# Will this change to a Trainium2 kernel pass its check?

The kernel runs 3 model parts in a row (bertb, ebf, cerebras) on the 8 cores of one Trainium2 chip. It is written with Tile and Bass and kept as a source tree under src/, which a build step joins into one file. The check builds it, runs it in the instruction-level simulator with the race detector on, and compares the outputs with a reference. The source before the change passes.

## The change

~~~diff
--- a/src/bertb/ffn.py
+++ b/src/bertb/ffn.py
@@ -68,7 +68,7 @@
         self.there["x1T", i] = (norms.turn0, norms.turn1)[i](k, y, self.there["normed", i])
         self.free[2] = self.there["x1T", i][0]
         if i:
-            pad(k, 4, 30)
+            pad(k, 4, 60)
             self.free |= dict.fromkeys((3, 4, 5), (k.s.att["ex"], ATT["ex"]))
             self.free[0] = self.there["normed", 1][1]
     def up(self, i, h):
@@ -112,11 +112,11 @@
             op = accumulate(k.nc, halves(k, i, DOWN[i])[b], [(t["hidT"][:, h, COLS[i]], part)], start=False, stop=h == 23)
         if h == 23 or (i == 0 and h % 6 == 5):
             y.up("pe", op)
-    def run(self, late_pads, following):
+    def run(self, late_pads, ebf):
         k, y, self.late_pads = self.k, self.y, late_pads
         for step, i, h in FLOW[3:]:
-            if step == "next":
-                following()
+            if step in ebf:
+                ebf[step]()
             elif step in ("project", "turn"):
                 getattr(self, step)(i)
             else:
--- a/src/bertb/plan.py
+++ b/src/bertb/plan.py
@@ -43,8 +43,8 @@
     return hid | A.table(arena, A.WORK, A.END, first + over_xs + ffn)
 PROJECT_AT = 23
 TURN_AT, UP_AT = 16, 20
-NEXT_AT = 18
-BESIDE = 12
+NEXT_AT, KEYS_AT = 13, 20
+BESIDE = 4
 def flow():
     out = [("vec", 1, 0), ("project", 1, 0), ("turn", 1, 0)]
     up0 = [("up", 0, h) for h in range(24)]
@@ -55,12 +55,12 @@
         if x >= UP_AT:
             out += up0[(x - UP_AT) * BESIDE // (48 - UP_AT) : (x - UP_AT + 1) * BESIDE // (48 - UP_AT)]
     for h in range(24):
-        out += [("next", 0, 0)] * (h == NEXT_AT) + up0[BESIDE + h : BESIDE + h + 1] + [("down", 0, h)]
+        out += [("next", 0, 0)] * (h == NEXT_AT) + [("keys", 0, 0)] * (h == KEYS_AT) + up0[BESIDE + h : BESIDE + h + 1] + [("down", 0, h)]
     return out
 def raises(step, tile, h):
     if step == "down":
         return int(h % 24 == 23 if tile else h % 6 == 5)
-    return {"vec": 3, "project": 1 + tile, "turn": 2, "next": 2, "up": 1}[step]
+    return {"vec": 3, "project": 1 + tile, "turn": 2, "next": 2, "keys": 8, "up": 1}[step]
 PE_PROJECT, PE_ATTEND, PE_VEC = 1, 18, 21
 FLOW, AFTER = flow(), {}
 PE_END = PE_VEC
--- a/src/cerebras/mlp.py
+++ b/src/cerebras/mlp.py
@@ -21,10 +21,10 @@
     norm.rstd(nc, s, dve + 1, stat, 128, base, EPS, t["par"])
     nc.vector.wait_ge(s.pool, pool + 1)
     rows, src = t["xhat4"][:, i, :].rearrange("p (r c) -> p r c", r=8), t["row_all"][:, :, i, 0:COLS]
-    nc.vector.tensor_scalar(rows[:, 0:4], src[:, 0:4], col(norm.MEAN), col(norm.RSTD), ALU.subtract, ALU.mult).then_inc(s.dve, 1)
+    nc.vector.tensor_scalar(rows[:, 0:5], src[:, 0:5], col(norm.MEAN), col(norm.RSTD), ALU.subtract, ALU.mult).then_inc(s.dve, 1)
     norm.shift_op(nc, s, pool + 1, stat, 128, base)
     nc.scalar.wait_ge(s.pool, pool + 2)
-    norm.normalize(nc, s, rows[:, 4:8], src[:, 4:8], stat, 128, base)
+    norm.normalize(nc, s, rows[:, 5:8], src[:, 5:8], stat, 128, base)
 def turn(k, n, i):
     nc, s, t = k.nc, k.s, k.t
     gain, bias = cols(t["vec"], column("cerebras_g_m"), 12), cols(t["vec"], column("cerebras_b_m"), 12)
--- a/src/ebf/norm_in.py
+++ b/src/ebf/norm_in.py
@@ -9,8 +9,8 @@
     norm.stats(nc, s, y.n.dve, halves(x), t["stat"], LOC, 16, EPS, t["par"])
     norm.apply(nc, s, y.n.dve + 4, y.n.pool + 1, t["xhat"][:], x, t["stat"], LOC, 16)
     y.add(dve=5, pool=1)
-    y.wait(nc.tensor, y.at("dve"), y.at("act"))
-    transpose.to_psum(nc, s, k.arena, t["xhat"], t["ident"], LOC, (0, 1))
+    y.wait(nc.tensor, y.at("dve"))
+    transpose.to_psum(nc, s, k.arena, t["xhat"], t["ident"], LOC, (6, 7))
     y.add(pe=2)
     nc.vector.wait_ge(s.pe, y.n.pe - 1)
     nc.scalar.wait_ge(s.pe, y.n.pe)
@@ -18,8 +18,8 @@
     for out, g, b in (("haT", "ebf_g_a", "ebf_b_a"), ("hgT", "ebf_g_g", "ebf_b_g")):
         outs = [t[out][:, c, :] for c in range(6)]
         gain, bias = cols(t["vec"], column(g), 6), cols(t["vec"], column(b), 6)
-        transpose.out_dve(nc, s, k.arena, outs, gain, bias, LOC, 0)
-        transpose.out_act(nc, s, k.arena, outs, gain, bias, LOC, 1)
+        transpose.out_dve(nc, s, k.arena, outs, gain, bias, LOC, 6)
+        transpose.out_act(nc, s, k.arena, outs, gain, bias, LOC, 7)
         y.add(dve=3, act=3)
         marks.append((y.at("dve"), y.at("act")))
     return marks
--- a/src/ebf/plan.py
+++ b/src/ebf/plan.py
@@ -10,8 +10,7 @@
         out += [("product", 2 * p - 2)] * (p > 0) + [("score", p + 1)] * (p < 5) + [("turn", 2 * p)]
         out += local[p : p + 1] + [("product", 2 * p - 1)] * (p > 0) + [("turn", 2 * p + 1)]
     return out + [("product", 10), ("product", 11)]
-PE_KEYS = before.PE_END
-PE_GATE = PE_KEYS + 8
+PE_GATE = before.PE_END
 PE_QUERIES = PE_GATE + 27
 PE_ATTEND = PE_QUERIES + 6
 ATTEND = attend_flow()
@@ -49,8 +48,8 @@
             ("key_all", [128, 8, 6, OWN], BF16, 35648),
             ("value_all", [128, 6, D], BF16, 44864),
             ("xhat", [LOC, D], BF16, 54080),
-            ("haT", [128, 6, LOC], BF16, 55616),
-            ("hgT", [128, 6, LOC], BF16, 57056),
+            ("haT", [128, 6, LOC], BF16, 64320),
+            ("hgT", [128, 6, LOC], BF16, 65760),
             ("key_own", [128, 6, OWN], BF16, 58496),
             ("value_own", [OWN, D], BF16, 59648),
             ("qT", [128, 6, 128], BF16, 61184),
@@ -77,10 +76,10 @@
     part = lambda b, done, *own: Unit(f"ebf_in{b}", [128, 6, D], by_chunks(w("in", D * b, D * b + D), 3), PE_GATE + done, *own)
     values, attended = before.PE_VEC, before.AFTER["turn", 1, 0]
     out = [
-        Unit("ebf_k", [128, 6, D], by_chunks(w("k", 0, D), 3), PE_KEYS + 7),
+        Unit("ebf_k", [128, 6, D], by_chunks(w("k", 0, D), 3), before.AFTER["keys", 0, 0] - 2),
         part(2, 6, (A.WORK + 15392, values)),
         part(3, 12, (A.WORK + 24608, values)),
-        Unit("ebf_v", [128, 6, D], by_chunks(w("v", 0, D), 3), PE_GATE, (A.WORK + 4608, attended)),
+        Unit("ebf_v", [128, 6, D], by_chunks(w("v", 0, D), 3), before.AFTER["keys", 0, 0], (A.WORK + 4608, attended)),
         bias(0), part(0, 19), part(1, 26),
         Unit("ebf_q", [128, 6, D], by_chunks(w("q", 0, D), 3), PE_ATTEND),
         bias(1),
--- a/src/ebf/project.py
+++ b/src/ebf/project.py
@@ -4,10 +4,10 @@
 from src.common.vec import column
 from src.ebf.config import LOC, OWN, own
 from src.ebf.plan import B_V
-def keys_values(k, y, turned):
+def keys_values(k, y, turned, left):
     nc, s, t = k.nc, k.s, k.t
     stream.arrived(nc.tensor, s, k.u["ebf_k"])
-    y.wait(nc.tensor, *turned)
+    y.wait(nc.tensor, *turned, y.at("act"))
     keys = []
     for m in range(6):
         keys.append(key(k, y, m, keys[m - 2] if m >= 2 else None))
@@ -19,7 +19,7 @@
             y.wait(nc.tensor, y.up("dve", op))
     stream.arrived(nc.tensor, s, k.u["ebf_v"])
     nc.tensor.wait_ge(s.first["row1"], 48)
-    y.wait(nc.tensor, y.at("pool"))
+    y.wait(nc.tensor, y.at("pool"), *left)
     return keys[4:], [value(k, y, b) for b in range(2)]
 def key(k, y, m, free):
     nc, t = k.nc, k.t
--- a/src/schedule.py
+++ b/src/schedule.py
@@ -79,12 +79,15 @@
     stream.load(nc, s, units[2:upto])
     nc.sync.wait_ge(s.keys, exchange.ARRIVED)
     stream.load(nc, s, units[upto:])
-    marks = []
-    def following():
+    turned = []
+    def norms_of_tile1():
         y.n = taps.select(k, norms.norm_m1(k, y.n, [bertb_plan.AFTER["down", 1, x] for x in (23, 47)]))
-        marks.extend(norm_in.emit(k, y))
-    flow.run(x1_pads, following)
-    return y, marks
+        turned.extend(norm_in.emit(k, y))
+    def keys():
+        ebf_project.send(k, y, *ebf_project.keys_values(k, y, *turned))
+        turned.append(y.n.dve)
+    flow.run(x1_pads, {"next": norms_of_tile1, "keys": keys})
+    return y, turned[-1]
 def early_loads(k, pid):
     early = [u for u in k.u.values() if not u.after]
     step = lambda lo, hi: stream.load(k.nc, k.s, early[lo:hi])
@@ -101,10 +104,7 @@
     step(8, 10)
     k.nc.sync.wait_ge(k.s.rx["mix0a"], 16)
     step(10, 11)
-def ebf(k, y, normed, pid):
-    keys, values = ebf_project.keys_values(k, y, normed[0])
-    ready = y.n.dve
-    ebf_project.send(k, y, keys, values)
+def ebf(k, y, ready, pid):
     n = y.n
     n = norms.norm_m0(k, n, bertb_plan.PE_END)
     normed = n.dve
~~~

## Review

The diff moves haT and hgT to offsets 64320 and 65760 in src/ebf/plan.py and removes PE_KEYS. Which tiles lie at those offsets in the table around that hunk, and which base do they use?

~~~text
$ cat -n src/ebf/plan.py | sed -n '1,80p'
1	from concourse import bass
2	from src.bertb import plan as before
3	from src.common import arena as A
4	from src.common.stream import Unit, by_chunks
5	from src.common.types import BF16, F32
6	from src.ebf.config import D, LOC, MID, OWN
7	def attend_flow():
8	    out, local = [("score", 0), ("taps", 0)], [("taps", 1), ("taps", 2), ("project", 0), ("project", 1)]
9	    for p in range(6):
10	        out += [("product", 2 * p - 2)] * (p > 0) + [("score", p + 1)] * (p < 5) + [("turn", 2 * p)]
11	        out += local[p : p + 1] + [("product", 2 * p - 1)] * (p > 0) + [("turn", 2 * p + 1)]
12	    return out + [("product", 10), ("product", 11)]
13	PE_KEYS = before.PE_END
14	PE_GATE = PE_KEYS + 8
15	PE_QUERIES = PE_GATE + 27
16	PE_ATTEND = PE_QUERIES + 6
17	ATTEND = attend_flow()
18	AFTER = {step: PE_ATTEND + i + 1 for i, step in enumerate(ATTEND)}
19	PE_PROJECT = PE_ATTEND + len(ATTEND)
20	PE_MERGE = PE_PROJECT + 8
21	PE_NORM_M = PE_MERGE + 5
22	PE_UP = PE_NORM_M + 2
23	PE_DOWN = PE_UP + 13
24	PE_HAND = PE_DOWN + 2
25	PE_END = PE_HAND + 1
26	B_V, B_MERGE, B_DOWN = 0, 768, 1536
27	PB = 1552
28	def tensors(arena):
29	    diagonals = A.table(arena, A.DIAG, A.WORK, [("dg7", [128, 12, 7, 128], BF16, 0), ("dg3", [128, 12, 3, 128], BF16, 21504)])
30	    return diagonals | A.table(
31	        arena, A.WORK, A.END,
32	        [
33	            ("rows1", [128, 2304], BF16, 0),
34	            ("mixn", [128, D], BF16, 4608),
35	            ("mixT1", [128, 6, LOC], BF16, 6144),
36	            ("aT", [128, 12, LOC], BF16, 9632),
37	            ("uT", [128, 12, LOC], BF16, 12512),
38	            ("cT", [128, 12, LOC], BF16, 15392),
39	            ("sq", [128, 12, LOC], BF16, 18272),
40	            ("mean_g", [128, LOC], F32, 21152),
41	            ("var_g", [LOC, 2], F32, 21632),
42	            ("diag_g", [LOC, LOC], F32, 27840),
43	            ("gated", [128, 12, MID], BF16, 22112),
44	            ("pairT", [128, 12, MID], BF16, 24576),
45	            ("mT", [128, 12, 128], BF16, 15392),
46	            ("ones_f", [128, 128], F32, 74592),
47	            ("prob", [128, 2, D], BF16, 29344),
48	            ("probT", [128, 2, 6, 128], BF16, 32416),
49	            ("key_all", [128, 8, 6, OWN], BF16, 35648),
50	            ("value_all", [128, 6, D], BF16, 44864),
51	            ("xhat", [LOC, D], BF16, 54080),
52	            ("haT", [128, 6, LOC], BF16, 55616),
53	            ("hgT", [128, 6, LOC], BF16, 57056),
54	            ("key_own", [128, 6, OWN], BF16, 58496),
55	            ("value_own", [OWN, D], BF16, 59648),
56	            ("qT", [128, 6, 128], BF16, 61184),
57	            ("x2", [OWN, D], BF16, 65792),
58	            ("xhat2", [OWN, D], BF16, 67328),
59	            ("h2T", [128, 6, OWN], BF16, 68864),
60	            ("hid1T", [128, 12, 128], BF16, 18464),
61	            ("y1", [OWN, D], BF16, 61184),
62	            ("hand_all", [128, 2, D], BF16, 62720),
63	            ("max_sum", [LOC, 24], F32, 28320),
64	            ("biased", [LOC, 2, D], F32, 62720),
65	            ("sel", [LOC, 128], BF16, 74336),
66	            ("ha_own", [128, 6, 128], BF16, 68672),
67	            ("xhat3", [32, D], BF16, 54080),
68	        ],
69	    )
70	def units(ins, pbpad, pid):
71	    w = lambda name, c0, c1: ins[f"ebf_w_{name}"][:, c0:c1].rearrange("(k p) n -> p k n", p=128)
72	    rows = lambda name, r0, r1: ins[f"ebf_w_{name}"][r0:r1, :].rearrange("(k p) n -> p k n", p=128)
73	    def bias(b):
74	        window = lambda q, r, n: bass.AP(pbpad, pid * -32 + (224 + 256 * q + r + 6 * b * PB), [[1, n], [PB, 6], [1, D]])
75	        parts = [(slice(40 * q + r, 40 * q + r + n), window(q, r, n)) for q in range(3) for r, n in ((0, 32), (32, 8))]
76	        return Unit(f"ebf_bias{b}", [LOC, 6, D], parts, AFTER[(("score", 3), ("turn", 11))[b]])
77	    part = lambda b, done, *own: Unit(f"ebf_in{b}", [128, 6, D], by_chunks(w("in", D * b, D * b + D), 3), PE_GATE + done, *own)
78	    values, attended = before.PE_VEC, before.AFTER["turn", 1, 0]
79	    out = [
80	        Unit("ebf_k", [128, 6, D], by_chunks(w("k", 0, D), 3), PE_KEYS + 7),
~~~

The diff places haT at 64320 and hgT at 65760, inside the range that biased (62720, F32, two rows of D) and x2 (65792) also name; the unit lines past 80 were not reached. The diff also edits src/bertb/plan.py: which bertb tiles occupy A.WORK while the earlier steps run, and how are the counts formed?

~~~text
$ cat -n src/bertb/plan.py | sed -n '1,80p'
1	from concourse import bass
2	from src.bertb.config import D, HALF, LOC, SEG0, T, WIDE
3	from src.common import arena as A
4	from src.common.stream import Unit, by_chunks
5	from src.common.types import BF16, F32
6	PAD = T + 8
7	def tensors(arena):
8	    first = [
9	        ("xs", [128, 10, D], BF16, 0),
10	        ("xT", [128, 6, PAD], BF16, 15360),
11	        ("wkqv", [128, 3, 6, 192], BF16, 30816),
12	        ("ka", [128, T], BF16, 42336),
13	        ("kb", [128, T], BF16, 44896),
14	        ("qa", [128, T], BF16, 47456),
15	        ("qbn", [64, PAD], BF16, 50016),
16	        ("qb", [128, 8 * HALF], BF16, 52608),
17	        ("vab", [128, 10, 2, 128], BF16, 54080),
18	        ("recv", [128, 8, WIDE], BF16, 59200),
19	        ("rows0", [128, 2112], BF16, 62272),
20	        ("own", [120, 2, D], BF16, 67136),
21	        ("gm_bm", [120, 2, D], BF16, 70208),
22	        ("pm", [128, 12], F32, 73280),
23	        ("bkq", [128, 3], F32, 73376),
24	        ("y0a", [128, 384], BF16, 73568),
25	        ("y0b", [120, D], BF16, 75104),
26	    ]
27	    over_xs = [
28	        ("pt", [128, 4, 512], BF16, 0),
29	        ("mixa", [64, PAD - SEG0 + 4], BF16, 4096),
30	        ("send", [128, 8, LOC], BF16, 6688),
31	        ("rinv", [64, 512], F32, 9632),
32	        ("nm", [128, 8, 128], BF16, 11712),
33	    ]
34	    ffn = [
35	        ("zhat1", [120, D], BF16, 13824),
36	        ("gm_bm0", [128, 2, 384], BF16, 33856),
37	        ("x1T", [128, 6, WIDE], BF16, 55616),
38	        ("tmp1", [120, D], F32, 57920),
39	        ("tmp0", [128, 384], F32, 62752),
40	        ("zhat0", [128, 384], BF16, 67136),
41	    ]
42	    hid = A.table(arena, A.DIAG, A.WORK, [("hidT", [128, 24, WIDE], BF16, 21504)])
43	    return hid | A.table(arena, A.WORK, A.END, first + over_xs + ffn)
44	PROJECT_AT = 23
45	TURN_AT, UP_AT = 16, 20
46	NEXT_AT = 18
47	BESIDE = 12
48	def flow():
49	    out = [("vec", 1, 0), ("project", 1, 0), ("turn", 1, 0)]
50	    up0 = [("up", 0, h) for h in range(24)]
51	    for h in range(24):
52	        out += [("project", 0, 0)] * (h == PROJECT_AT) + [("up", 1, h)]
53	    for x in range(48):
54	        out += [("turn", 0, 0)] * (x == TURN_AT) + [("down", 1, x)]
55	        if x >= UP_AT:
56	            out += up0[(x - UP_AT) * BESIDE // (48 - UP_AT) : (x - UP_AT + 1) * BESIDE // (48 - UP_AT)]
57	    for h in range(24):
58	        out += [("next", 0, 0)] * (h == NEXT_AT) + up0[BESIDE + h : BESIDE + h + 1] + [("down", 0, h)]
59	    return out
60	def raises(step, tile, h):
61	    if step == "down":
62	        return int(h % 24 == 23 if tile else h % 6 == 5)
63	    return {"vec": 3, "project": 1 + tile, "turn": 2, "next": 2, "up": 1}[step]
64	PE_PROJECT, PE_ATTEND, PE_VEC = 1, 18, 21
65	FLOW, AFTER = flow(), {}
66	PE_END = PE_VEC
67	for item in FLOW:
68	    PE_END += raises(*item)
69	    AFTER[item] = PE_END
70	ATT = {"sc": 48, "mx": 48, "nm": 16, "rw": 16, "rc": 5, "st": 50, "ex": 50, "av": 50, "mv": 5}
71	B_KQV, B_O, B_DOWN = 0, 576, 1344
72	def units(ins):
73	    wo, up, down = ins["bertb_w_o"], ins["bertb_w_up"], ins["bertb_w_down"]
74	    lo, hi = slice(0, 64), slice(64, 128)
75	    out = []
76	    for h in range(2):
77	        a = bass.AP(wo, 128 * h * D, [[D, 64], [192 * D, 4], [1, D]])
78	        b = bass.AP(wo, 64 * D, [[D, 64], [192 * D, 4], [1, D]])
79	        out.append(Unit(f"bertb_wo{h}", [128, 4, D], [(lo, a), (hi, b)], AFTER["project", 0, 0]))
80	    for b in range(4):
~~~

The printed lines give the tiles and the counts, but stop within the units: x1T starts at 55616 and ends before 57920, rows0 (128 by 2112 in BF16, from 62272) ends at 66496, and zhat0 starts at 67136, so the new haT and hgT share bytes with rows0 and zhat0; B_DOWN is 1344, inside those bytes. Steps "up" of tile 0 now run to h 19. Which instructions of src/bertb/ffn.py read rows0, and which banks are used?

~~~text
$ cat -n src/bertb/ffn.py | sed -n '1,80p'
1	from src.bertb import norms
2	from src.bertb.config import LOC, WIDE
3	from src.bertb.plan import AFTER, ATT, B_DOWN, B_O, FLOW, PE_END
4	from src.common import hidden, stream, vec
5	from src.common.mm import accumulate, cols, pad, pair
6	from src.common.types import ACT
7	from src.common.vec import column
8	from src.ebf import taps
9	COLS = (slice(0, 64), slice(64, WIDE))
10	TOKENS = (slice(0, 64), slice(64, LOC))
11	PROJECT, UP, DOWN = (1, 0), ((3, 5, 0, 2), (3, 4, 5, 0)), (4, 6)
12	EARLY = 6
13	def halves(k, i, bank):
14	    if i:
15	        return [pair(k.arena, bank, 128)[:, b] for b in range(2)]
16	    return [k.arena.bank(bank, 64, 384, row0=64 * b) for b in range(2)]
17	def pads(k, y):
18	    y.wait(k.nc.gpsimd, y.at("pool"))
19	    for name in ("recv", "hidT"):
20	        y.up("pool", k.nc.gpsimd.memset(k.t[name][:, :, LOC:], 0.0))
21	def late_pads(k, y):
22	    y.wait(k.nc.gpsimd, (k.s.pe, AFTER["turn", 1, 0]))
23	    return [y.up("pool", k.nc.gpsimd.memset(ap, 0.0)) for ap in (k.t["x1T"][:, :, LOC:], k.t["rows1"][:])]
24	class Flow:
25	    def __init__(self, k, y, pads):
26	        self.k, self.y, self.pads, self.free, self.there, self.bias = k, y, pads, {}, {}, cols(k.t["vec"], column("bertb_b_up"), 24)
27	    def beside(self):
28	        k, y = self.k, self.y
29	        out = {35: [self.vec], 37: [lambda: self.residual(1)], 42: [lambda: self.project(1)]}
30	        for c in range(EARLY):
31	            out.setdefault(36 + c, []).append(lambda c=c: taps.gate(k, y, c, c + 1))
32	        return out
33	    def vec(self):
34	        k, y = self.k, self.y
35	        k.nc.tensor.wait_ge(k.s.att["mx"], ATT["mx"])
36	        y.n = vec.transpose(k.nc, k.s, y.n, k.arena, k.t["vec_rows"], k.t["ident"], k.t["vec"], 2)
37	        self.free[2] = y.at("dve")
38	        taps.query_bias(k, y)
39	    def residual(self, i):
40	        k, t = self.k, self.k.t
41	        k.nc.tensor.wait_ge(k.s.first["own"], 64)
42	        k.nc.tensor.wait_ge(k.s.first["rows0"], 32)
43	        rows, m = ((64, 64), (120, 128))[i]
44	        for b, ps in enumerate(halves(k, i, PROJECT[i])):
45	            accumulate(k.nc, ps, [(t["ident"][0:rows, 0:m], t["own"][0:rows, i, 384 * b : 384 * b + 384])], stop=False)
46	        for b, ps in enumerate(halves(k, i, PROJECT[i])):
47	            accumulate(k.nc, ps, [(t["ones"][:, 0:m], t["rows0"][:, B_O + 384 * b : B_O + 384 * b + 384])], start=False, stop=False)
48	    def project(self, i):
49	        k, y, t = self.k, self.y, self.k.t
50	        wo = [k.u[f"bertb_wo{h}"] for h in range(2)]
51	        if i:
52	            for w in wo:
53	                stream.arrived(k.nc.tensor, k.s, w)
54	            y.wait(k.nc.tensor, self.pads)
55	        else:
56	            self.residual(0)
57	        for sem in (("mix0b", "mix0c"), ("mix0a",))[i]:
58	            k.nc.tensor.wait_ge(k.s.rx[sem], 16)
59	        marks, ps = [], halves(k, i, PROJECT[i])
60	        for r, b in [(r, b) for b in range(2) for r in range(8)] if i else [(r, b) for r in range(8) for b in range(2)]:
61	            w = wo[r % 2].tensor[:, r // 2, 384 * b : 384 * b + 384]
62	            op = accumulate(k.nc, ps[b], [(t["recv"][:, r, COLS[i]], w)], start=False, stop=r == 7)
63	            if r == 7 and (i or b):
64	                marks.append(y.up("pe", op))
65	        self.there["normed", i] = norms.norm_a1(k, y, marks) if i else norms.norm_a0(k, y)
66	    def turn(self, i):
67	        k, y = self.k, self.y
68	        self.there["x1T", i] = (norms.turn0, norms.turn1)[i](k, y, self.there["normed", i])
69	        self.free[2] = self.there["x1T", i][0]
70	        if i:
71	            pad(k, 4, 30)
72	            self.free |= dict.fromkeys((3, 4, 5), (k.s.att["ex"], ATT["ex"]))
73	            self.free[0] = self.there["normed", 1][1]
74	    def up(self, i, h):
75	        k, y, t = self.k, self.y, self.k.t
76	        w = k.u[f"bertb_up{h // 6}"]
77	        if h == 0:
78	            y.wait(k.nc.tensor, *self.there["x1T", i])
79	        if i and h % 6 == 0:
80	            stream.arrived(k.nc.tensor, k.s, w)
~~~

Line 46 to 47 of src/bertb/ffn.py read only the B_O columns in residual, and line 11 gives DOWN banks 4 and 6 and UP banks 3, 5, 0, 2 for tile 0; the reader of B_DOWN, the rest of up and all of down were not in those lines. Where is the DOWN bias read, and what bank wait does each up of tile 0 carry up to h 23?

~~~text
$ cat -n src/bertb/ffn.py | sed -n '74,130p'
74	    def up(self, i, h):
75	        k, y, t = self.k, self.y, self.k.t
76	        w = k.u[f"bertb_up{h // 6}"]
77	        if h == 0:
78	            y.wait(k.nc.tensor, *self.there["x1T", i])
79	        if i and h % 6 == 0:
80	            stream.arrived(k.nc.tensor, k.s, w)
81	        bank = UP[i][h % 4]
82	        ps = k.arena.bank(bank, 128, (64, 120)[i])
83	        weights = lambda c: w.tensor[:, c, 128 * (h % 6) : 128 * (h % 6) + 128]
84	        pairs = [(weights(c), t["x1T"][:, c, TOKENS[i]]) for c in range(6)]
85	        hidden.chunk(k, ps, pairs, self.free[bank], y.n.pe + 1, t["hidT"][:, h, TOKENS[i]], ACT.Gelu_apprx_tanh, self.bias[h])
86	        y.add(pe=1, act=1)
87	        self.free[bank] = self.there["hid", i, h] = y.at("act")
88	    def down_bias(self, i):
89	        k, t = self.k, self.k.t
90	        m = (64, 128)[i]
91	        if i:
92	            k.nc.tensor.wait_ge(k.s.att["mv"], ATT["mv"])
93	            self.y.wait(k.nc.tensor, self.late_pads)
94	        else:
95	            self.y.wait(k.nc.tensor, self.free[DOWN[0]])
96	        for b, ps in enumerate(halves(k, i, DOWN[i])):
97	            accumulate(k.nc, ps, [(t["ones"][:, 0:m], t["rows0"][:, B_DOWN + 384 * b : B_DOWN + 384 * b + 384])], stop=False)
98	        for c in range(3):
99	            for b, ps in enumerate(halves(k, i, DOWN[i])):
100	                accumulate(k.nc, ps[:, 128 * c : 128 * c + 128], [(t["x1T"][:, 3 * b + c, COLS[i]], t["ident"][:])], start=False, stop=False)
101	    def down(self, i, h):
102	        k, y, t = self.k, self.y, self.k.t
103	        if h == 0:
104	            self.down_bias(i)
105	        each, h = ([h // 24] if i else [0, 1]), h % 24
106	        w = k.u[f"bertb_down{h // 6}"]
107	        if each == [0] and h % 6 == 0:
108	            stream.arrived(k.nc.tensor, k.s, w)
109	        y.wait(k.nc.tensor, self.there["hid", i, h])
110	        for b in each:
111	            part = w.tensor[:, h % 6, 384 * b : 384 * b + 384]
112	            op = accumulate(k.nc, halves(k, i, DOWN[i])[b], [(t["hidT"][:, h, COLS[i]], part)], start=False, stop=h == 23)
113	        if h == 23 or (i == 0 and h % 6 == 5):
114	            y.up("pe", op)
115	    def run(self, late_pads, following):
116	        k, y, self.late_pads = self.k, self.y, late_pads
117	        for step, i, h in FLOW[3:]:
118	            if step == "next":
119	                following()
120	            elif step in ("project", "turn"):
121	                getattr(self, step)(i)
122	            else:
123	                getattr(self, step)(i, h)
124	            if (step, i, h) == ("up", 1, 12):
125	                taps.gate(k, y, EARLY, 12)
126	        assert y.n.pe == PE_END
~~~

The diff puts the step next in front of later up steps, adds the step keys at h 20, behind the last up step, and makes keys_values take the argument left. From the hunk in src/ebf/project.py: which PSUM banks do key and value use, which marks do they wait for, and who evacuates them?

~~~text
$ cat -n src/ebf/project.py | sed -n '1,75p'
1	from src.common import exchange, stream
2	from src.common.mm import accumulate, cols, pair
3	from src.common.types import ACT, ALU
4	from src.common.vec import column
5	from src.ebf.config import LOC, OWN, own
6	from src.ebf.plan import B_V
7	def keys_values(k, y, turned):
8	    nc, s, t = k.nc, k.s, k.t
9	    stream.arrived(nc.tensor, s, k.u["ebf_k"])
10	    y.wait(nc.tensor, *turned)
11	    keys = []
12	    for m in range(6):
13	        keys.append(key(k, y, m, keys[m - 2] if m >= 2 else None))
14	        if m == 0:
15	            y.wait(nc.vector, *turned)
16	            for g in range(3):
17	                src = t["haT"][:, :, 40 * g + 4 : 40 * g + 36].rearrange("p c (i a) -> p c a i", a=2)
18	                op = nc.vector.tensor_copy(t["ha_own"][:, :, 32 * g : 32 * g + 32].rearrange("p c (a i) -> p c a i", a=2), src)
19	            y.wait(nc.tensor, y.up("dve", op))
20	    stream.arrived(nc.tensor, s, k.u["ebf_v"])
21	    nc.tensor.wait_ge(s.first["row1"], 48)
22	    y.wait(nc.tensor, y.at("pool"))
23	    return keys[4:], [value(k, y, b) for b in range(2)]
24	def key(k, y, m, free):
25	    nc, t = k.nc, k.t
26	    bias = cols(t["vec"], column("ebf_b_k"), 6)[m]
27	    ps, w, dst = k.arena.bank(2 + m % 2, 128, OWN), k.u["ebf_k"].tensor, t["key_own"][:, m, :]
28	    there = y.up("pe", accumulate(nc, ps, [(w[:, c, 128 * m : 128 * m + 128], own(t["haT"][:, c, :])) for c in range(6)], after=free))
29	    y.wait(nc.scalar if m % 2 else nc.vector, there)
30	    if m % 2:
31	        return y.up("act", nc.scalar.activation(out=dst, in_=ps, func=ACT.Identity, bias=bias))
32	    return y.up("dve", nc.vector.tensor_scalar(dst, ps, bias, None, ALU.add))
33	def value(k, y, b):
34	    nc, t = k.nc, k.t
35	    ps, part = pair(k.arena, 6, 128)[:, b], slice(384 * b, 384 * b + 384)
36	    accumulate(nc, ps, [(t["ones"][:, 0:128], t["rows1"][:, B_V + 384 * b : B_V + 384 * b + 384])], stop=False)
37	    there = y.up("pe", accumulate(nc, ps, [(t["ha_own"][:, c, :], k.u["ebf_v"].tensor[:, c, part]) for c in range(6)], start=False))
38	    dst, src = t["value_own"][:, part], pair(k.arena, 6, OWN)[:, b]
39	    y.wait(nc.scalar if b else nc.vector, there)
40	    return y.up("act", nc.scalar.copy(dst, src)) if b else y.up("dve", nc.vector.tensor_copy(dst, src))
41	def send(k, y, keys, values):
42	    nc, t = k.nc, k.t
43	    nc.gpsimd.wait_ge(k.s.tx, 48)
44	    exchange.granted(k, "kv_free")
45	    y.wait(nc.gpsimd, *keys)
46	    to, mine = t["key_all"][:].rearrange("p r m q -> p r (m q)"), t["key_own"][:].rearrange("p m q -> p (m q)")
47	    exchange.gather(k, to, mine, "key", "R p f -> S p R f", k.s.keys)
48	    y.wait(nc.gpsimd, *values)
49	    exchange.gather(k, t["value_all"][:], t["value_own"][:], "val", "R (g i) f -> S (R i) g f", g=6)
50	def queries(k, n):
51	    nc, s, t = k.nc, k.s, k.t
52	    w = k.u["ebf_q"]
53	    stream.arrived(nc.tensor, s, w)
54	    bias = cols(t["vec"], column("ebf_b_q"), 6)
55	    for m in range(6):
56	        ps, free = k.arena.bank(6 + m % 2, 128, LOC), (s.act, n.act + m - 1) if m >= 2 else None
57	        accumulate(nc, ps, [(w.tensor[:, c, 128 * m : 128 * m + 128], t["haT"][:, c, :]) for c in range(6)], after=free).then_inc(s.pe, 1)
58	        nc.scalar.wait_ge(s.pe, n.pe + m + 1)
59	        nc.scalar.activation(out=t["qT"][:, m, 0:LOC], in_=ps[:, ::-1], func=ACT.Identity, bias=bias[m], scale=0.125).then_inc(s.act, 1)
60	    return n._replace(pe=n.pe + 6, act=n.act + 6)
~~~

The listing of ffn.py shows down_bias reading rows0 and x1T ahead of each tile's down steps. In project.py key uses banks 2 and 3 and value banks 6 and 7; the diff puts the keys behind the current act count and the values behind left, the hgT marks. Open: hgT (65760 plus 6 by 120 by 2 bytes, if LOC is 120) against zhat0 at 67136 and against biased, and tmp1 against key_own. Where in src are these tiles and haT and hgT read or written?

~~~text
$ grep -rnE '"(zhat0|zhat1|tmp0|tmp1|haT|hgT|biased|x2|rows0|y0a|y0b|own|kv_free|hand_all|gm_bm)"|kv_free|^LOC|^D, |WIDE.*=|zhat\{|tmp\{' src
src/ebf/config.py:5:LOC = 3 * WIN
src/ebf/norm_in.py:7:    x = t["y0b"][:]
src/ebf/norm_in.py:18:    for out, g, b in (("haT", "ebf_g_a", "ebf_b_a"), ("hgT", "ebf_g_g", "ebf_b_g")):
src/ebf/hand.py:15:    exchange.gather(k, k.t["hand_all"][:], k.t["xhat3"][:], "hand", "R (a i) f -> S (R i) a f", a=2)
src/ebf/mlp.py:13:    nc.scalar.copy(halves(t["x2"][:]), x).then_inc(s.act, 1)
src/ebf/mlp.py:47:        accumulate(nc, ps, [(t["ident"][0:OWN, :], t["x2"][:, part])], stop=False)
src/ebf/project.py:17:                src = t["haT"][:, :, 40 * g + 4 : 40 * g + 36].rearrange("p c (i a) -> p c a i", a=2)
src/ebf/project.py:28:    there = y.up("pe", accumulate(nc, ps, [(w[:, c, 128 * m : 128 * m + 128], own(t["haT"][:, c, :])) for c in range(6)], after=free))
src/ebf/project.py:44:    exchange.granted(k, "kv_free")
src/ebf/project.py:57:        accumulate(nc, ps, [(w.tensor[:, c, 128 * m : 128 * m + 128], t["haT"][:, c, :]) for c in range(6)], after=free).then_inc(s.pe, 1)
src/ebf/merge.py:50:        accumulate(nc, ps, [(t["sel"][:], t["y0b"][:, part])], stop=False)
src/ebf/gate.py:26:        pairs, pe = [(weights(c), t["hgT"][:, c, :]) for c in range(6)], n.pe + i + 1 + (i >= SUM_AT) + (i >= VAR_AT)
src/ebf/plan.py:52:            ("haT", [128, 6, LOC], BF16, 55616),
src/ebf/plan.py:53:            ("hgT", [128, 6, LOC], BF16, 57056),
src/ebf/plan.py:57:            ("x2", [OWN, D], BF16, 65792),
src/ebf/plan.py:62:            ("hand_all", [128, 2, D], BF16, 62720),
src/ebf/plan.py:64:            ("biased", [LOC, 2, D], F32, 62720),
src/ebf/attend.py:16:            y.wait(k.nc.tensor, self.done["biased", 2 * pair - 1])
src/ebf/attend.py:32:        out, least, scores = t["biased"][:, h % 2, :], t["max_sum"][:, h : h + 1], self.scores(h)[0:LOC]
src/ebf/attend.py:33:        self.done["biased", h] = y.up("dve", softmax.biased_neg_max(k.nc, out, least, scores, unit.tensor[:, h % 6, :], MOST))
src/ebf/attend.py:36:        y.wait(k.nc.scalar, self.done["biased", h], *([self.done["turn", h - 2]] if h >= 2 else [self.rows]))
src/ebf/attend.py:38:        self.done["exp", h] = y.up("act", softmax.exponential_of_negated(k.nc, t["prob"][0:LOC, h % 2, :], t["biased"][:, h % 2, :], neg, total))
src/schedule.py:70:    exchange.grant(k, "kv_free", pe=bertb_plan.AFTER["turn", 1, 0])
src/common/consts.py:32:    nc.vector.memset(t["rows0"][:], 0.0).then_inc(s.dve, 1)
src/common/sems.py:18:RX = ("mix0a", "mix0b", "mix0c", "key", "val", "hand", "seg2", "mix2a", "mix2b", "row2a", "row2b", "sum2a", "sum2b", "out0", "out1", "out2a", "out2b", "kv_free", "hand_free", "cer_free")
src/common/sems.py:19:FIRST = ("pid", "wk", "wq", "wv", "x0", "x1", "x2", "x3", "x4", "vec", "row", "rows0", "xpad", "own", "bcast", "bcast0", "pbpad", "row1", "row2", "vec2", "xs2")
src/cerebras/project.py:23:            op = nc.tensor.transpose(k.arena.bank16(7 * a, 128, 128, 128 * c), t["hand_all"][:, a, 128 * c : 128 * c + 128], t["ident"][:])
src/cerebras/plan.py:14:FROM_BEFORE = ("ident", "ones", "vec", "par", "bit", "stat", "hand_all", "rows2", "bqk2")
src/bertb/config.py:11:LOC = 64 + SEGS * WIN
src/bertb/config.py:13:WIDE = 64 + 128
src/bertb/output.py:5:    y0a, y0b, out = k.t["y0a"], k.t["y0b"], k.dram["y0"]
src/bertb/project.py:30:    heads = {"row": select(k, y, k.t["rows0"][0:1, B_KQV : B_KQV + 576].rearrange("p (i c) -> p i c", i=3), ("row", 48))}
src/bertb/project.py:58:            k.arena.bank(7, 128, 1, j), t["rows0"][:, B_KQV + 192 * j : B_KQV + 192 * j + 128], t["ones"][:, 0:1], start=True, stop=True
src/bertb/project.py:104:    op = accumulate(nc, ps, [(t["ones"][:, 0:128], t["rows0"][:, B_KQV + 384 : B_KQV + 512])], start=False)
src/bertb/plan.py:19:        ("rows0", [128, 2112], BF16, 62272),
src/bertb/plan.py:20:        ("own", [120, 2, D], BF16, 67136),
src/bertb/plan.py:21:        ("gm_bm", [120, 2, D], BF16, 70208),
src/bertb/plan.py:24:        ("y0a", [128, 384], BF16, 73568),
src/bertb/plan.py:25:        ("y0b", [120, D], BF16, 75104),
src/bertb/plan.py:35:        ("zhat1", [120, D], BF16, 13824),
(64 lines in all)
~~~

The diff replaces the function following in src/schedule.py with norms_of_tile1 and keys; above it stand loads that wait for s.keys. How is upto chosen, and what runs between the send of the keys and the gate?

~~~text
$ cat -n src/schedule.py | sed -n '58,136p'
58	    n = project.half_of_b(k, n)
59	    nc.gpsimd.remote_dma_hostgen_rebase()
60	    y = Tally(k, n)
61	    queries = y.at("pool")
62	    ffn.pads(k, y)
63	    flow = ffn.Flow(k, y, y.at("pool"))
64	    mix.send_segs(k, y)
65	    mix.send_a(k)
66	    attend_order.emit(k, y, queries, flow.beside())
67	    tables.load(k, tables.GELU)
68	    flow.turn(1)
69	    mix.send_b(k)
70	    exchange.grant(k, "kv_free", pe=bertb_plan.AFTER["turn", 1, 0])
71	    x1_pads, rows1 = ffn.late_pads(k, y)
72	    load.late_sync(k)
73	    units = [u for u in k.u.values() if 0 < u.after <= ebf_plan.PE_PROJECT]
74	    stream.load(nc, s, units[:2])
75	    ebf_load.rows(k, rows1[1])
76	    nc.sync.wait_ge(s.tx, 48)
77	    nc.sync.wait_ge(s.first["pbpad"], 48)
78	    upto = [u.name for u in units].index("ebf_out0")
79	    stream.load(nc, s, units[2:upto])
80	    nc.sync.wait_ge(s.keys, exchange.ARRIVED)
81	    stream.load(nc, s, units[upto:])
82	    marks = []
83	    def following():
84	        y.n = taps.select(k, norms.norm_m1(k, y.n, [bertb_plan.AFTER["down", 1, x] for x in (23, 47)]))
85	        marks.extend(norm_in.emit(k, y))
86	    flow.run(x1_pads, following)
87	    return y, marks
88	def early_loads(k, pid):
89	    early = [u for u in k.u.values() if not u.after]
90	    step = lambda lo, hi: stream.load(k.nc, k.s, early[lo:hi])
91	    step(0, 4)
92	    load.rows_sync(k)
93	    load.own_sync(k, pid)
94	    ebf_load.position_bias(k)
95	    step(4, 6)
96	    vec.load(k.nc, k.s, k.ins, k.t["vec_rows"], 0, 12)
97	    step(6, 8)
98	    vec.load(k.nc, k.s, k.ins, k.t["vec_rows"], 12, None)
99	    cer_load.columns(k, pid)
100	    load.own_last(k, pid)
101	    step(8, 10)
102	    k.nc.sync.wait_ge(k.s.rx["mix0a"], 16)
103	    step(10, 11)
104	def ebf(k, y, normed, pid):
105	    keys, values = ebf_project.keys_values(k, y, normed[0])
106	    ready = y.n.dve
107	    ebf_project.send(k, y, keys, values)
108	    n = y.n
109	    n = norms.norm_m0(k, n, bertb_plan.PE_END)
110	    normed = n.dve
111	    y = Tally(k, n)
112	    taps.merge(k, y, 0, 4)
113	    n = taps.prob_rows(k, y.n)
114	    rows = k.s.pool, n.pool
115	    y = Tally(k, gate.up(k, n, ready, normed))
116	    scaled = gate.scale(k, y)
117	    y.n = ebf_project.queries(k, y.n)
118	    queries = y.at("act")
119	    gained = gate.gains(k, y, scaled)
120	    attention = ebf_attend.Attention(k, y, rows)
121	    attention.begin(queries, scaled, gate.edges(k, y, gained[:1], slice(0, 7)))
122	    taps.late_pads(k, y, gained)
123	    attention.run(gate.edges(k, y, gained, slice(7, 12)))
124	    exchange.grant(k, "hand_free", dve=y.n.dve)
125	    output.send(k, y.n)
126	    exchange.granted(k, "hand_free")
127	    y.n = cer_load.zero(k, y.n)
128	    cer_load.rows(k, y.n, pid)
129	    stream.load(k.nc, k.s, [u for u in k.u.values() if u.after > ebf_plan.PE_PROJECT])
130	    merge.project(k, y)
131	    n = merge.emit(k, y.n)
132	    n = fold.bias_column(k, n)
133	    column = n.dve
134	    n = mlp.norm_m(k, n)
135	    normed = n.dve
136	    n = mlp.turn(k, n, normed)
~~~

The diff moves the call of norms.norm_m1 forward and leaves norm_m0 after the keys. In src/bertb/norms.py, which engine reads banks 6 and 7, and which tiles does norm_m1 write?

~~~text
$ cat -n src/bertb/norms.py | sed -n '1,80p'
1	from src.bertb.config import EPS
2	from src.common import norm
3	from src.common.mm import cols, halves, pair
4	from src.common.types import ACT, ALU
5	from src.common.vec import column
6	def stats0(k, n, ps, shift):
7	    nc, s, stat = k.nc, k.s, k.t["stat"]
8	    nc.vector.bn_stats(out=stat[:, 0:6], in_=ps).then_inc(s.dve, 1)
9	    nc.vector.wait_ge(s.dve, n.dve + 1)
10	    nc.vector.tensor_copy(stat[0:64, 6:12], stat[64:128, 0:6]).then_inc(s.dve, 1)
11	    nc.vector.wait_ge(s.dve, n.dve + 2)
12	    two = stat[0:64, 0:12].rearrange("p (a b) -> p a b", a=2)
13	    nc.vector.bn_aggr(out=stat[0:64, norm.MEAN : norm.VAR + 1], in_=two).then_inc(s.dve, 1)
14	    norm.rstd(nc, s, n.dve + 3, stat, 64, 0, EPS, k.t["par"])
15	    if shift:
16	        norm.shift_op(nc, s, n.pool + 1, stat, 64, 0)
17	    nc.vector.wait_ge(s.pool, n.pool + 1 + shift)
18	    last = norm.SHIFT if shift else norm.RSTD
19	    nc.vector.tensor_copy(stat[64:128, norm.MEAN : last + 1], stat[0:64, norm.MEAN : last + 1]).then_inc(s.dve, 1)
20	def norm_a1(k, y, there):
21	    x1, t, out = pair(k.arena, 0, 120), k.t, halves(k.t["zhat1"][:])
22	    norm.stats(k.nc, k.s, y.n.dve, x1, t["stat"], 120, 16, EPS, k.t["par"], there)
23	    y.add(dve=4, pool=1)
24	    marks = []
25	    for b in range(2):
26	        norm.apply(k.nc, k.s, y.n.dve, y.n.pool, out[:, b], x1[:, b], t["stat"], 120, 16)
27	        y.add(dve=1)
28	        marks.append(y.at("dve"))
29	    return marks
30	def turn1(k, y, normed):
31	    nc, t = k.nc, k.t
32	    gain, bias = cols(t["vec"], column("bertb_g_a"), 6), cols(t["vec"], column("bertb_b_a"), 6)
33	    src = lambda c: k.arena.bank16(2 if c < 4 else 1, 128, 120, 120 * (c % 4))
34	    for c in range(6):
35	        if c % 3 == 0:
36	            y.wait(nc.tensor, normed[c // 3])
37	        op = nc.tensor.transpose(src(c), t["zhat1"][:, 128 * c : 128 * c + 128], t["ident"][0:120, 0:120])
38	        if c in (3, 5):
39	            y.wait(nc.vector if c == 3 else nc.scalar, y.up("pe", op))
40	    for c in range(6):
41	        out = t["x1T"][:, c, 64:184]
42	        if c < 4:
43	            y.up("dve", nc.vector.tensor_scalar(out, src(c), gain[c], bias[c], ALU.mult, ALU.add))
44	        else:
45	            y.up("act", nc.scalar.activation(out=out, in_=src(c), func=ACT.Identity, bias=bias[c], scale=gain[c]))
46	    return y.at("dve"), y.at("act")
47	def norm_a0(k, y):
48	    x0 = k.arena.bank(1, 128, 384)
49	    y.wait(k.nc.vector, y.at("pe"))
50	    stats0(k, y.n, x0, True)
51	    y.add(dve=5, pool=2)
52	    y.wait(k.nc.scalar, y.at("dve"))
53	    norm.normalize(k.nc, k.s, k.t["zhat0"][:], x0, k.t["stat"], 128, 0)
54	    y.add(act=1)
55	    return y.at("act")
56	def turn0(k, y, normed):
57	    nc, t = k.nc, k.t
58	    gain, bias = cols(t["vec"], column("bertb_g_a"), 6), cols(t["vec"], column("bertb_b_a"), 6)
59	    src = lambda c, lo, n: k.arena.bank16((2, 2, 1)[c], 128, n, 128 * (c % 2) + lo)
60	    y.wait(nc.tensor, normed)
61	    for c in range(3):
62	        op = nc.tensor.transpose(src(c, 0, 128), t["zhat0"][:, 128 * c : 128 * c + 128], t["ident"][:])
63	        if c:
64	            y.wait(nc.vector if c == 1 else nc.scalar, y.up("pe", op))
65	    for c in range(3):
66	        for half in range(2):
67	            chunk = c + 3 * half
68	            out, ps = t["x1T"][:, chunk, 0:64], src(c, 64 * half, 64)
69	            if c < 2:
70	                y.up("dve", nc.vector.tensor_scalar(out, ps, gain[chunk], bias[chunk], ALU.mult, ALU.add))
71	            else:
72	                y.up("act", nc.scalar.activation(out=out, in_=ps, func=ACT.Identity, bias=bias[chunk], scale=gain[chunk]))
73	    return y.at("dve"), y.at("act")
74	def norm_m1(k, n, pe):
75	    nc, s, t = k.nc, k.s, k.t
76	    ps = pair(k.arena, 6, 120)
77	    nc.vector.wait_ge(s.first["bcast"], 32)
78	    norm.stats(nc, s, n.dve, ps, t["stat"], 120, 16, EPS, k.t["par"], [(s.pe, x) for x in pe])
79	    nc.vector.wait_ge(s.dve, n.dve + 4)
80	    scale(k, n._replace(dve=n.dve + 4, pool=n.pool + 1), halves(t["tmp1"][:]), ps, halves(t["gm_bm"][:, 0, :]), t["stat"][0:120, 16:32])
~~~

norm_m1 takes its statistics from banks 6 and 7 on the vector engine and writes tmp1 through scale; norm_a0 writes zhat0 and turn0 reads it, both before the down steps of tile 0. The grep did not show LOC in numbers or tmp0's readers. In src/common/stream.py, how are units placed, and on which count does a load wait, now that up of tile 0 ends at h 19 and ebf_k is needed at h 20?

~~~text
$ cat -n src/common/stream.py | sed -n '1,80p'
1	from typing import NamedTuple
2	from src.common.arena import BASE, N_SLOT, SLOT
3	from src.common.sems import N_LOAD
4	from src.common.types import BF16
5	class Unit(NamedTuple):
6	    name: str
7	    shape: list
8	    parts: list
9	    done: int
10	    own: tuple = ()
11	def by_chunks(source, k):
12	    rows = slice(None)
13	    return [((rows, slice(0, k)), source[:, 0:k]), ((rows, slice(k, None)), source[:, k:])]
14	class Placed(NamedTuple):
15	    name: str
16	    tensor: object
17	    sem: int
18	    before: int
19	    behind: int
20	    parts: list
21	    after: int
22	def place(arena, units):
23	    out, ring, counts = {}, [], [0] * N_LOAD
24	    for u, unit in enumerate(units):
25	        offset, after = unit.own or (BASE + len(ring) % N_SLOT * SLOT, ring[-N_SLOT].done if len(ring) >= N_SLOT else 0)
26	        ring += [] if unit.own else [unit]
27	        before = counts[u % N_LOAD]
28	        behind = counts[u % N_LOAD] = before + 16 * len(unit.parts)
29	        tensor = arena.place(unit.name, unit.shape, BF16, offset)
30	        out[unit.name] = Placed(unit.name, tensor, u % N_LOAD, before, behind, unit.parts, after)
31	    return out
32	def load(nc, s, units):
33	    for p in units:
34	        if p.after:
35	            nc.sync.wait_ge(s.pe, p.after)
36	        if p.before:
37	            nc.sync.wait_ge(s.load[p.sem], p.before)
38	        for index, source in p.parts:
39	            nc.sync.dma_start(out=p.tensor[index], in_=source).then_inc(s.load[p.sem], 16)
40	def arrived(engine, s, p):
41	    engine.wait_ge(s.load[p.sem], p.behind)
~~~

src/common/stream.py lines 22 to 36 place units without own in a ring of N_SLOT slots, and a load waits in queue order for done of the unit N_SLOT back. What is N_SLOT, who else names PE_KEYS or the entry points with changed arguments, and what are the sizes WIN, COLS and D?

~~~text
$ grep -rnE 'PE_KEYS|^N_SLOT|N_SLOT *=|N_SLOT, |Unit\(|stream\.place|place\(arena|place\(k|^COLS|^WIN|^D\b|^SEGS|^OWN|ebf\(k|following|keys_values|N_LOAD =|pad\(k|def pad|exchange\.grant' src
src/ebf/config.py:1:D = 768
src/ebf/config.py:4:WIN = 40
src/ebf/config.py:8:OWN = 96
src/ebf/project.py:7:def keys_values(k, y, turned):
src/ebf/project.py:44:    exchange.granted(k, "kv_free")
src/ebf/plan.py:13:PE_KEYS = before.PE_END
src/ebf/plan.py:14:PE_GATE = PE_KEYS + 8
src/ebf/plan.py:76:        return Unit(f"ebf_bias{b}", [LOC, 6, D], parts, AFTER[(("score", 3), ("turn", 11))[b]])
src/ebf/plan.py:77:    part = lambda b, done, *own: Unit(f"ebf_in{b}", [128, 6, D], by_chunks(w("in", D * b, D * b + D), 3), PE_GATE + done, *own)
src/ebf/plan.py:80:        Unit("ebf_k", [128, 6, D], by_chunks(w("k", 0, D), 3), PE_KEYS + 7),
src/ebf/plan.py:83:        Unit("ebf_v", [128, 6, D], by_chunks(w("v", 0, D), 3), PE_GATE, (A.WORK + 4608, attended)),
src/ebf/plan.py:85:        Unit("ebf_q", [128, 6, D], by_chunks(w("q", 0, D), 3), PE_ATTEND),
src/ebf/plan.py:89:        out.append(Unit(f"ebf_out{b}", [128, 6, D], by_chunks(rows("out", D * b, D * b + D), 3), AFTER["project", 1]))
src/ebf/plan.py:90:    out.append(Unit("ebf_o", [128, 6, D], by_chunks(w("o", 0, D), 3), PE_MERGE))
src/ebf/plan.py:92:        out.append(Unit(f"ebf_merge{b}", [128, 6, D], by_chunks(rows("merge", D * b, D * b + D), 3), PE_NORM_M))
src/ebf/plan.py:94:        out.append(Unit(f"ebf_up{b}", [128, 6, D], by_chunks(w("mup", D * b, D * b + D), 3), PE_UP + 6 * b + 6))
src/ebf/plan.py:96:        out.append(Unit(f"ebf_down{b}", [128, 6, D], by_chunks(rows("mdown", D * b, D * b + D), 3), PE_HAND))
src/schedule.py:38:            k.u.update(stream.place(arena, bertb_plan.units(ins) + ebf_plan.units(ins, dram["pbpad"], pid) + cer_plan.units(ins, pid)))
src/schedule.py:40:            n = ebf(k, *bertb(k, pid), pid)
src/schedule.py:70:    exchange.grant(k, "kv_free", pe=bertb_plan.AFTER["turn", 1, 0])
src/schedule.py:83:    def following():
src/schedule.py:86:    flow.run(x1_pads, following)
src/schedule.py:104:def ebf(k, y, normed, pid):
src/schedule.py:105:    keys, values = ebf_project.keys_values(k, y, normed[0])
src/schedule.py:124:    exchange.grant(k, "hand_free", dve=y.n.dve)
src/schedule.py:126:    exchange.granted(k, "hand_free")
src/schedule.py:147:    exchange.grant(k, "cer_free", dve=n.dve)
src/common/mm.py:10:def pad(k, bank, n):
src/common/arena.py:4:N_SLOT = 11
src/common/stream.py:2:from src.common.arena import BASE, N_SLOT, SLOT
src/common/stream.py:5:class Unit(NamedTuple):
src/common/stream.py:22:def place(arena, units):
src/common/sems.py:2:N_LOAD = 8
src/cerebras/config.py:2:D = 1536
src/cerebras/config.py:4:COLS = 192
src/cerebras/plan.py:55:        out.append(Unit(f"cerebras_{name}", [128, 12, 256], by_chunks(w, 6), PE_PROJECT + 2 * i + 4))
src/cerebras/plan.py:57:    out.append(Unit("cerebras_o", [128, 12, COLS], by_chunks(rows("o"), 6), PE_NORM))
src/cerebras/plan.py:59:        out.append(Unit(f"cerebras_up{b}", [128, 6, HID], by_chunks(rows("up")[:, 6 * b : 6 * b + 6], 3), PE_SUM))
src/cerebras/plan.py:61:        out.append(Unit(f"cerebras_down{b}", [128, 6, 768], by_chunks(rows("down")[:, :, 768 * b : 768 * b + 768], 3), PE_SUM))
src/cerebras/attend.py:41:    exchange.granted(k, "cer_free")
(52 lines in all)
~~~

norm_m1 was cut off at its call of scale. The diff lets the tensor engine write banks 6 and 7 in norm_in behind the vector count without the scalar count: which engine does scale of src/bertb/norms.py read banks 6 and 7 with, and which tiles does norm_m0 write beside hgT?

~~~text
$ cat -n src/bertb/norms.py | sed -n '80,125p'
80	    scale(k, n._replace(dve=n.dve + 4, pool=n.pool + 1), halves(t["tmp1"][:]), ps, halves(t["gm_bm"][:, 0, :]), t["stat"][0:120, 16:32])
81	    nc.vector.scalar_tensor_tensor(
82	        t["y0b"][:], t["tmp1"][:], t["stat"][0:120, 16 + norm.RSTD : 17 + norm.RSTD], t["gm_bm"][:, 1, :], ALU.mult, ALU.add
83	    ).then_inc(s.dve, 1)
84	    return n._replace(dve=n.dve + 6, pool=n.pool + 1)
85	def norm_m0(k, n, pe):
86	    nc, s, t = k.nc, k.s, k.t
87	    ps = k.arena.bank(4, 128, 384)
88	    nc.vector.wait_ge(s.first["bcast0"], 64)
89	    nc.vector.wait_ge(s.pe, pe)
90	    stats0(k, n, ps, False)
91	    nc.vector.wait_ge(s.dve, n.dve + 5)
92	    scale(k, n._replace(dve=n.dve + 5, pool=n.pool + 1), t["tmp0"][:], ps, t["gm_bm0"][:, 0, :], t["stat"][:, 0:16])
93	    rstd = t["stat"][:, norm.RSTD : norm.RSTD + 1]
94	    nc.vector.scalar_tensor_tensor(t["y0a"][:], t["tmp0"][:], rstd, t["gm_bm0"][:, 1, :], ALU.mult, ALU.add).then_inc(s.dve, 1)
95	    return n._replace(dve=n.dve + 7, pool=n.pool + 1)
96	def scale(k, n, tmp, ps, gain, stat):
97	    nc, s = k.nc, k.s
98	    nc.vector.scalar_tensor_tensor(tmp, ps, stat[:, norm.MEAN : norm.MEAN + 1], gain, ALU.subtract, ALU.mult).then_inc(s.dve, 1)
99	    nc.vector.wait_ge(s.dve, n.dve + 1)
100	    nc.vector.wait_ge(s.pool, n.pool)
~~~

The hunk in src/cerebras/mlp.py gives row group 4 of xhat4 to the vector engine instead of the scalar engine. On which counts does turn wait before it reads each column block of xhat4?

~~~text
$ cat -n src/cerebras/mlp.py | sed -n '1,60p'
1	from src.cerebras.config import COLS, EPS
2	from src.cerebras.plan import B_DOWN
3	from src.common import exchange, hidden, norm, stream
4	from src.common.mm import accumulate, cols, warm
5	from src.common.types import ACT, ALU, F32
6	from src.common.vec import column
7	TURN = ((0, 5), (6, 7))
8	UP = (1, 2, 3)
9	DOWN = (4, 0, 5, 4)
10	ON_DVE = 7
11	PE = {"turn": (0, 8), "up": (2, 14), "down": (10, 20)}
12	ACT_AT = {"norm": (0, 6), "turn": (1, 13), "up": (7, 20), "down": (18, 26)}
13	DVE = {"norm": (0, 10), "turn": (3, 13), "down": (20, 22)}
14	END = {"pe": 24, "act": 28, "dve": 24, "pool": 4}
15	def normed(k, n, i):
16	    nc, s, t = k.nc, k.s, k.t
17	    stat, base, dve, pool = t["stat"], 16 * i, n.dve + DVE["norm"][i], n.pool + 2 * i
18	    col = lambda c: stat[:, base + c : base + c + 1]
19	    nc.vector.wait_ge(s.rx["row2" + "ab"[i]], 16)
20	    nc.vector.bn_aggr(out=stat[:, base + norm.MEAN : base + norm.VAR + 1], in_=t["row_all"][:, :, i, COLS:].bitcast(F32)).then_inc(s.dve, 1)
21	    norm.rstd(nc, s, dve + 1, stat, 128, base, EPS, t["par"])
22	    nc.vector.wait_ge(s.pool, pool + 1)
23	    rows, src = t["xhat4"][:, i, :].rearrange("p (r c) -> p r c", r=8), t["row_all"][:, :, i, 0:COLS]
24	    nc.vector.tensor_scalar(rows[:, 0:4], src[:, 0:4], col(norm.MEAN), col(norm.RSTD), ALU.subtract, ALU.mult).then_inc(s.dve, 1)
25	    norm.shift_op(nc, s, pool + 1, stat, 128, base)
26	    nc.scalar.wait_ge(s.pool, pool + 2)
27	    norm.normalize(nc, s, rows[:, 4:8], src[:, 4:8], stat, 128, base)
28	def turn(k, n, i):
29	    nc, s, t = k.nc, k.s, k.t
30	    gain, bias = cols(t["vec"], column("cerebras_g_m"), 12), cols(t["vec"], column("cerebras_b_m"), 12)
31	    pe = n.pe + PE["turn"][i]
32	    src = lambda c: k.arena.bank16(TURN[i][c >= ON_DVE], 128, 128, 128 * (c - ON_DVE if c >= ON_DVE else c))
33	    nc.tensor.wait_ge(s.dve, n.dve + DVE["norm"][i] + 3)
34	    nc.tensor.wait_ge(s.act, n.act + ACT_AT["norm"][i] + 1)
35	    for c in range(12):
36	        op = nc.tensor.transpose(src(c), t["xhat4"][:, i, 128 * c : 128 * c + 128], t["ident"][:])
37	        if c in (ON_DVE - 1, 11):
38	            op.then_inc(s.pe, 1)
39	    nc.vector.wait_ge(s.pe, pe + 1)
40	    nc.scalar.wait_ge(s.pe, pe + 2)
41	    for c in range(12):
42	        dst = t["h4T"][:, c, 128 * i : 128 * i + 128]
43	        if c < ON_DVE:
44	            nc.vector.tensor_scalar(dst, src(c), gain[c], bias[c], ALU.mult, ALU.add).then_inc(s.dve, 1)
45	        else:
46	            nc.scalar.activation(out=dst, in_=src(c), func=ACT.Identity, bias=bias[c], scale=gain[c]).then_inc(s.act, 1)
47	def up(k, n, i):
48	    nc, s, t = k.nc, k.s, k.t
49	    bias = cols(t["vec"], column("cerebras_b_up"), 6)
50	    pe, act = n.pe + PE["up"][i], n.act + ACT_AT["up"][i]
51	    nc.tensor.wait_ge(s.dve, n.dve + DVE["turn"][i] + ON_DVE)
52	    nc.tensor.wait_ge(s.act, n.act + ACT_AT["turn"][i] + 12 - ON_DVE)
53	    for b in range(2):
54	        stream.arrived(nc.tensor, s, k.u[f"cerebras_up{b}"])
55	    rows = slice(128 * i, 128 * i + 128)
56	    for h in range(6):
57	        w = lambda c: k.u[f"cerebras_up{c // 6}"].tensor[:, c % 6, 128 * h : 128 * h + 128]
58	        pairs, free = [(w(c), t["h4T"][:, c, rows]) for c in range(12)], (s.act, act + h - 2) if h >= 3 else None
59	        hidden.chunk(k, k.arena.bank(UP[h % 3], 128, 128), pairs, free, pe + h + 1, t["hid4T"][:, h, rows], ACT.Gelu_apprx_tanh, bias[h])
60	def down(k, n, i):
~~~

Both cerebras turn counts precede each transpose (lines 33 to 34), scale and norm_m1 read banks 6 and 7 on the vector engine, and N_SLOT is 11; LOC is 120. The unit lines of src/bertb/plan.py past 80, gate.up's waits and mm.pad were not read. Question for this run: do the shared bytes, earlier keys and dropped scalar wait stay ordered?

## Verdict

1. The change runs next at h 13 and keys at h 20 of tile 0's down steps and delays its up steps to h 19. haT and hgT leave x1T's bytes, which up still reads.
2. They now take 64320 to 67200, over rows0, own and zhat0. Their readers shown there are on the tensor engine (ffn.py 44-47, 97; norms.py 62), ahead of norm_in's transposes, whose counts the writers await. biased and x2 also share bytes; biased is likely written behind scores, which follow gate and queries.
3. Banks 6 and 7 held down of tile 1. norm_m1 reads them on the vector engine (norms.py 76-82), so the vector wait suffices without the scalar wait. Banks 0 and 1 are avoided because up uses 0.
4. Keys use banks 2 and 3; the added scalar count covers the last gelu. left covers hgT's evacuation before values take 6 and 7.
5. Counts: keys raises 8 inside PE_END, and PE_GATE equals it. AFTER of keys less 2 is behind the sixth key.
6. With 11 slots, ebf_k likely follows ten early units; ebf_v waits for turn 1. Neither shown wait depends on keys. send's grant is at turn 1, so no cycle appears.
7. Cerebras turn waits for both engines (mlp.py 33-34), so the new split is covered.
8. Open, weighed as low: gate.up's waits, mm.pad and the unread unit lines. The heaviest risk, the bytes of step 2, comes out ordered.

Forecast: passes.

## The check

~~~text
tile_stack_bertb_ebf_cerebras.py: 49 modules, 2329 lines
Relative error of output 0 in the simulator: 3.541e-03
Relative error of output 1 in the simulator: 5.659e-03
Relative error of output 2 in the simulator: 6.470e-03
1 passed
~~~

## What the pass rests on

The verdict's question is answered: the changed kernel passed, with relative errors 3.541e-03, 5.659e-03 and 6.470e-03. Keys now follow up 23 of tile 0 by one down step, and bank 2 is the bank of both up 23 and key 0. The question here: does the added scalar count in keys_values alone separate the two?

The count y.at("act") on line 10 of src/ebf/project.py holds the tensor engine until the scalar engine has read the last gelu input. UP[0] puts up 23 in bank 2 and up 20 in bank 3, and key 0 and key 1 write those banks. Down steps through h 19 wait for hid 19 at most, and the haT marks are older than up 17. Without this count key 0 should overwrite bank 2 while gelu 23 still reads it, a data race.

~~~diff
--- a/src/ebf/project.py
+++ b/src/ebf/project.py
@@ -7,7 +7,7 @@
 def keys_values(k, y, turned, left):
     nc, s, t = k.nc, k.s, k.t
     stream.arrived(nc.tensor, s, k.u["ebf_k"])
-    y.wait(nc.tensor, *turned, y.at("act"))
+    y.wait(nc.tensor, *turned)
     keys = []
     for m in range(6):
         keys.append(key(k, y, m, keys[m - 2] if m >= 2 else None))
~~~

The build should succeed, then the race detector should stop the run with a RaceCondition on PSUM bank 2, between key 0's matmul on the tensor engine and the scalar engine's gelu read of up 23.

~~~text
tile_stack_bertb_ebf_cerebras.py: 49 modules, 2329 lines
E   concourse.bass_interp.WorkerRaceCondition: Worker process crashed during simulation: 1 (exit code 1), 2 (exit code 1), 3 (exit code 1), 4 (exit code 1), 5 (exit code 1), 6 (exit code 1), 7 (exit code 1), 8 (exit code 1)
E   Worker 1 raised bass_rust.PsumBankConflict: PSUM bank conflict (core 0): Activation READ(psum) and the earlier PE WRITE(psum) both use PSUM bank 2, partitions 0-31, and nothing orders them: the earlier instruction is PE instruction #850 and engine Activation is only synchronized with PE instructions through #846. Two engines may not access one 2048-byte PSUM bank within the same 32-partition quadrant at the same time, reads included and whether or not their bytes overlap (here partitions 0-127 on PE and 0-127 on Activation): the bank is one single-ported RAM per partition and the hardware does not arbitrate. On trn2 the NEFF runs to completion and NRT reports TRAINIUM_NC_ERROR_TYPE_PSUM_COLLISION (NRT_EXEC_COMPLETED_WITH_ERR, code 1004), a colliding read can return corrupted data and a colliding Activation or DVE write is mostly dropped; measured for every pairing of a PE write, an Activation read or write and a DVE read or write in one block, clean across quadrants and across banks. Order the two with a semaphore wait, or put them on different banks. (neuron-cc's scheduler fence
E   Prior Instruction I-2117 :  PE Matmult out=[dt.float32@psum_set+1024:[[4096, 128], [1, 96]]] in=[dt.bfloat16@timed_kernel/haT_154_set+124:[[720, 128], [40, 3], [1, 32]], dt.bfloat16@timed_kernel/ebf_k_226_set+768:[[4608, 128], [1, 128]]] start_tensor_calc=False stop_tensor_calc=False tile_size=(128, 128) tile_position=(0, 0)  layer=timed_kernel
E   Current Instruction I-2109 : ACT Activation wait:S[pe]>=86 out=[dt.bfloat16@timed_kernel/hidT_104_set+4416:[[4608, 128], [1, 64]]] in=[dt.float32@psum_set+1024:[[4096, 128], [1, 64]], dt.float32@timed_kernel/vec_97_set+23:[[384, 128], [1, 1]], 1, 0] func=ActivationFunctionType.Gelu_apprx_tanh  update:S[act]++1 layer=timed_kernel
E   Prior WRITE AP: PhysicalAccessPattern(ap=[[4096, 128], [1, 96]], offset=1024, dtype=dt.float32, dynamic_ap_info=None, memref='psum', memsetref='psum_set', shape_register=None, bass_ap=None)
E   Current READ AP: PhysicalAccessPattern(ap=[[4096, 128], [1, 64]], offset=1024, dtype=dt.float32, dynamic_ap_info=None, memref='psum', memsetref='psum_set', shape_register=None, bass_ap=None)
E   Prior Instruction Traceback:
E     File "test_sim_stack_bertb_ebf_cerebras.py", line 1161, in test_tile_stack_bertb_ebf_cerebras
E       _rtest()
E     File "test_sim_stack_bertb_ebf_cerebras.py", line 867, in test_tile_stack_bertb_ebf_cerebras
E       _ret = tile_stack_bertb_ebf_cerebras_kernel(tc, ins, outs)
E     File "src/main.py:15, in tile_stack_bertb_ebf_cerebras_kernel
E       schedule__run(tc, ins, outs)
E     File "src/schedule.py:40, in schedule__run
E       n = schedule__ebf(k, *schedule__bertb(k, pid), pid)
E     File "src/schedule.py:89, in schedule__bertb
E       flow.run(x1_pads, {"next": norms_of_tile1, "keys": keys})
E     File "src/bertb/ffn.py:119, in run
E       ebf[step]()
E     File "src/schedule.py:87, in keys
E       ebf_project__send(k, y, *ebf_project__keys_values(k, y, *turned))
E     File "src/ebf/project.py:13, in ebf_project__keys_values
E       keys.append(ebf_project__key(k, y, m, keys[m - 2] if m >= 2 else None))
E     File "src/ebf/project.py:28, in ebf_project__key
E       there = y.up("pe", common_mm__accumulate(nc, ps, [(w[:, c, 128 * m : 128 * m + 128], ebf_config__own(t["haT"][:, c, :])) for c in range(6)], after=free))
E     File "src/common/mm.py:3, in common_mm__accumulate
E       op = nc.tensor.matmul(out, lhsT, rhs, start=start and i == 0, stop=stop and i == len(pairs) - 1)
E   Current Instruction Traceback:
E     File "test_sim_stack_bertb_ebf_cerebras.py", line 1161, in test_tile_stack_bertb_ebf_cerebras
E       _rtest()
E     File "test_sim_stack_bertb_ebf_cerebras.py", line 867, in test_tile_stack_bertb_ebf_cerebras
E       _ret = tile_stack_bertb_ebf_cerebras_kernel(tc, ins, outs)
E     File "src/main.py:15, in tile_stack_bertb_ebf_cerebras_kernel
E       schedule__run(tc, ins, outs)
E     File "src/schedule.py:40, in schedule__run
E       n = schedule__ebf(k, *schedule__bertb(k, pid), pid)
E     File "src/schedule.py:89, in schedule__bertb
E       flow.run(x1_pads, {"next": norms_of_tile1, "keys": keys})
E     File "src/bertb/ffn.py:123, in run
E       getattr(self, step)(i, h)
...
E       common_hidden__chunk(k, ps, pairs, self.free[bank], y.n.pe + 1, t["hidT"][:, h, bertb_ffn__TOKENS[i]], common_types__ACT.Gelu_apprx_tanh, self.bias[h])
E     File "src/common/hidden.py:6, in common_hidden__chunk
E       nc.scalar.activation(out=out, in_=ps, func=func, bias=bias).then_inc(s.act, 1)
E   (The other workers' errors are in this exception's `raised`, and on stderr.)
1 failed
~~~

## Why

In the changed kernel, up 23 of tile 0 uses PSUM bank 2 (UP[0] in src/bertb/ffn.py), and key 0 in src/ebf/project.py writes that bank after one more down step. With y.at("act") on line 10 the check passed. With only that count removed, worker 1 raised PsumBankConflict on bank 2, between key 0's matmul and the gelu of up 23, whose output starts at offset 4416 of hidT, 23 times 192. The runs do not isolate the moved haT and hgT, left, or banks 6 and 7.

In these runs key 0 held where the tensor engine had first waited for a scalar count no older than gelu 23's, before the change for instance in down 23 (ffn.py 109), after it through y.at("act"); with waits for older counts alone it failed.

Read before the verdict: src/ebf/plan.py:1-80, src/bertb/plan.py:1-80, src/bertb/ffn.py:1-80, src/bertb/ffn.py:74-130, src/ebf/project.py:1-75, src/schedule.py:58-136, src/bertb/norms.py:1-80, src/common/stream.py:1-80, src/bertb/norms.py:80-125, src/cerebras/mlp.py:1-60.
